# Will this change to a Trainium2 kernel pass its check?

The kernel runs 3 model parts in a row (swinl, fnetl, tinyllama) on the 8 cores of one Trainium2 chip. It is written with Tile and Bass and kept as a source tree under src/, which a build step joins into one file. The check builds it, runs it in the instruction-level simulator with the race detector on, and compares the outputs with a reference. The source before the change passes.

## The change

~~~diff
--- a/src/schedule.py
+++ b/src/schedule.py
@@ -123,7 +123,7 @@
         fourier.send(k, a)
     tokens.add(k, "yf", 2, 3, 6)
     tokens.first(k, 2, 3, 6, tokens.nothing, tokens.nothing, lambda: tokens.begin_first(k, 0, 2, 2))
-    k.stream.pieces(3, k.at["yf2"])
+    k.stream.pieces(3, k.at["yf2_sent"])
     tokens.send_transposed(k, "xT2", "x1hi", "xT2", 2, 3, 7, k.dve)
     tokens.low_part(k, 2)
     k.stream.pieces(6, k.at["xT2_sent"])
@@ -144,7 +144,7 @@
     for a in range(2):
         tokens.low_part(k, a)
     tokens.begin_second(k, 2, 3, 6)
-    mlp.send_parts(k, k.at["red2_2"])
+    k.stream.pieces(2, k.at["red2_2"])
     tokens.add(k, "red2_", 2, 3, 6)
     tokens.second_statistics(k, 2, 3, 6, tokens.nothing, lambda: mlp.critical_rows(k, 0, 0), lambda: mlp.critical_rows(k, 1, 1))
     tokens.second(k, 2, 3, 6)
@@ -155,6 +155,7 @@
     inputs.scale(k, 6)
     gate_up.fold(k, 2, 3)
     fnetl_mlp.up(k, "xT01", (2, 3))
+    mlp.send_parts(k, k.at["z"])
 def tinyllama(k):
     inputs.sort(k)
     for a in range(2):
@@ -162,9 +163,7 @@
         gate_up.matmuls(k, (a,))
         for n in range(2):
             fnetl_mlp.down_half(k, a, 0, n, 6 + n)
-        fnetl_mlp.send(k, a, k.at["z"])
-    mlp.finish(k, 2, k.at["y0c0"], k.at["y0c1"])
-    mlp.send_rows(k)
+        fnetl_mlp.send(k, a)
     gate_up.fold(k, 6, 7)
     gate_up.matmuls(k, (2, 3))
     inputs.rows(k, 7)
@@ -179,13 +178,15 @@
     gate_up.transpose(k, 1, 4)
     down.residual(k, (3,))
     down.first_half(k, (3,))
+    mlp.finish(k, 2, k.at["y0c0"], k.at["y0c1"])
+    mlp.send_rows(k)
+    tokens.begin_second(k, 0, 2, 5)
+    tokens.add(k, "red2_", 0, 2, 5)
+    tokens.second_statistics(k, 0, 2, 5)
+    tokens.second(k, 0, 2, 5)
     down.second_half(k)
-    tokens.begin_second(k, 0, 2, 2)
-    tokens.add(k, "red2_", 0, 2, 2)
-    tokens.second_statistics(k, 0, 2, 2)
-    tokens.second(k, 0, 2, 2)
+    for a in range(2):
+        tokens.send_rows(k, a)
     k.rank = k.nc.sync.partition_id()
     down.sums(k)
-    for a in range(2):
-        tokens.send_rows(k, a)
 
~~~

## Review

The diff moves mlp.send_parts, mlp.finish, mlp.send_rows and the second token block in src/schedule.py. What are the lines in which the moved calls stand?

~~~text
$ cat -n src/schedule.py | sed -n '139,195p'
139	    fnetl_mlp.send(k, 2)
140	    tokens.first(k, 0, 2, 2, tokens.nothing, tokens.nothing, lambda: [mlp.down(k, "e", 0, n, n, k.act) for n in range(2)])
141	    mlp.down(k, "e", 1, 0, 0, k.act)
142	    tokens.send_transposed(k, "xT01", "x1hi", "xT01", 0, 2, 7, k.dve)
143	    mlp.down(k, "e", 1, 1, 1, k.act)
144	    for a in range(2):
145	        tokens.low_part(k, a)
146	    tokens.begin_second(k, 2, 3, 6)
147	    mlp.send_parts(k, k.at["red2_2"])
148	    tokens.add(k, "red2_", 2, 3, 6)
149	    tokens.second_statistics(k, 2, 3, 6, tokens.nothing, lambda: mlp.critical_rows(k, 0, 0), lambda: mlp.critical_rows(k, 1, 1))
150	    tokens.second(k, 2, 3, 6)
151	    warm(k, 2, 7, hot(k))
152	    tokens.send_transposed(k, "z", "y1o", "xT2", 2, 3, 7, k.dve)
153	    k.stream.until("w_dn3_3", k.at["z_sent"])
154	    inputs.squares(k)
155	    inputs.scale(k, 6)
156	    gate_up.fold(k, 2, 3)
157	    fnetl_mlp.up(k, "xT01", (2, 3))
158	def tinyllama(k):
159	    inputs.sort(k)
160	    for a in range(2):
161	        gate_up.fold(k, 4 + a)
162	        gate_up.matmuls(k, (a,))
163	        for n in range(2):
164	            fnetl_mlp.down_half(k, a, 0, n, 6 + n)
165	        fnetl_mlp.send(k, a, k.at["z"])
166	    mlp.finish(k, 2, k.at["y0c0"], k.at["y0c1"])
167	    mlp.send_rows(k)
168	    gate_up.fold(k, 6, 7)
169	    gate_up.matmuls(k, (2, 3))
170	    inputs.rows(k, 7)
171	    gate_up.matmuls(k, (4, 5))
172	    gate_up.matmuls(k, (6, 7), (0,))
173	    gate_up.silu(k, 0)
174	    gate_up.matmuls(k, (6, 7), (1,))
175	    gate_up.silu(k, 1)
176	    gate_up.transpose(k, 0, 1)
177	    down.residual(k, (0, 1, 2))
178	    down.first_half(k, (0, 1, 2))
179	    gate_up.transpose(k, 1, 4)
180	    down.residual(k, (3,))
181	    down.first_half(k, (3,))
182	    down.second_half(k)
183	    tokens.begin_second(k, 0, 2, 2)
184	    tokens.add(k, "red2_", 0, 2, 2)
185	    tokens.second_statistics(k, 0, 2, 2)
186	    tokens.second(k, 0, 2, 2)
187	    k.rank = k.nc.sync.partition_id()
188	    down.sums(k)
189	    for a in range(2):
190	        tokens.send_rows(k, a)
~~~

Lines 139 to 190 showed the whole tail: the change moves mlp.send_parts to after fnetl_mlp.up, drops the z wait in fnetl_mlp.send, and uses bank argument 5. Where are these functions and marks defined?

~~~text
$ grep -rnE 'def (send_parts|finish|send_rows|send|begin_second|add|second_statistics|second|down_half|critical_rows|pieces|until|up|second_half|first_half|sums|send_transposed|residual|begin_first|transpose|first|low_part)\(|_sent|red2_|"z"|y0c' src
src/swinl/mix.py:14:def transpose(k, m, bank):
src/swinl/ln_mid.py:52:def send(k, name, *after):
src/swinl/mlp.py:7:def up(k, batch, banks):
src/swinl/mlp.py:54:def send_parts(k, *after):
src/swinl/mlp.py:56:def finish(k, b0, *after):
src/swinl/mlp.py:68:def critical_rows(k, n, bank):
src/swinl/mlp.py:78:    k.at[f"y0c{n}"] = copy(k, k.act, t["y0"][64:128, 384 * n : 384 * n + 384], out[64:128, :])
src/swinl/mlp.py:79:    k.give([k.at[f"y0c{n}"]], bank)
src/swinl/mlp.py:80:def send_rows(k):
src/swinl/mlp.py:82:    to_rank0(k, "y0g", lambda r: [(rows[r], k.t["y0"][:])], [(rows[0], k.t["y0"][:])], *(k.at[f"{name}{n}"] for name in ("y0_", "y0c") for n in range(2)))
src/swinl/attention.py:49:def transpose(k, p, j):
src/swinl/oproj.py:7:def add(k, m):
src/swinl/oproj.py:21:def residual(k):
src/schedule.py:77:    k.stream.pieces(3, k.at["mix_got2_sent"], k.at["x_got_sent"])
src/schedule.py:100:    k.stream.pieces(2, k.at["h2cg"], k.at["x1_1"], *(k.at[f"mix_got{m}_sent"] for m in range(3)))
src/schedule.py:110:    k.stream.pieces(2, k.at["redc2_sent"])
src/schedule.py:129:    k.stream.pieces(6, k.at["xT2_sent"])
src/schedule.py:147:    mlp.send_parts(k, k.at["red2_2"])
src/schedule.py:148:    tokens.add(k, "red2_", 2, 3, 6)
src/schedule.py:152:    tokens.send_transposed(k, "z", "y1o", "xT2", 2, 3, 7, k.dve)
src/schedule.py:153:    k.stream.until("w_dn3_3", k.at["z_sent"])
src/schedule.py:165:        fnetl_mlp.send(k, a, k.at["z"])
src/schedule.py:166:    mlp.finish(k, 2, k.at["y0c0"], k.at["y0c1"])
src/schedule.py:184:    tokens.add(k, "red2_", 0, 2, 2)
src/common/norm.py:7:def finish(k, st, mv, eps, m):
src/common/stream.py:8:    def add(self, loads):
src/common/stream.py:18:    def until(self, last, *after):
src/common/stream.py:22:    def pieces(self, n, *after):
src/common/consts.py:21:def first(k):
src/common/exchange.py:4:    def send(self, name, dst, src, *after, **form):
src/common/exchange.py:11:        k.at[name + "_sent"] = sent, k.nc.gpsimd.remote_dma_broadcast_local_sem_inc
src/common/exchange.py:12:        k.sent.append(k.at[name + "_sent"])
src/common/gather.py:8:    got, sent = k.tc.alloc_semaphore(f"{name}_got", fresh=True), k.tc.alloc_semaphore(f"{name}_sent")
src/tinyllama/down.py:5:def residual(k, chunks):
src/tinyllama/down.py:17:def first_half(k, chunks):
src/tinyllama/down.py:21:def second_half(k):
src/tinyllama/down.py:32:def sums(k):
src/tinyllama/inputs.py:14:    k.dve.wait(k.at["z"], k.at["v_red2_2"])
src/tinyllama/gate_up.py:36:def transpose(k, c, b):
src/fnetl/tokens.py:11:def begin_first(k, lo, hi, bank):
(61 lines in all)
~~~

The grep placed send_parts, finish, critical_rows and send_rows in src/swinl/mlp.py and inputs.py line 14 waits for z. What does src/swinl/mlp.py move, read and write in these functions?

~~~text
$ cat -n src/swinl/mlp.py | sed -n '1,80p'
1	from src.common.gather import to_rank0
2	from src.common.lanes import copy
3	from src.common.types import ACT, OP
4	from src.swinl.config import BATCHES, HIDDEN_TILES
5	from src.swinl.ln_in import col
6	from src.swinl.ln_mid import normalized
7	def up(k, batch, banks):
8	    nc, t = k.nc, k.t
9	    lo, hi = BATCHES[batch]
10	    h, w = normalized(k, batch, True), t["w_up1"][:].rearrange("p k (c m) -> p k m c", m=HIDDEN_TILES)
11	    k.pe.wait(k.at["w_up1"], k.at["h2cg" if batch == "c" else "h2deg"])
12	    for m in range(HIDDEN_TILES):
13	        k.take(banks[m])
14	        out = k.arena.bank(banks[m])[:, : 128 * (hi - lo)]
15	        for kt in range(6):
16	            inst = nc.tensor.matmul(out, lhsT=w[:, kt, m, :], rhs=h[:, :, kt, :], start=kt == 0, stop=kt == 5)
17	        gelu(k, batch, m, out, k.pe.mark(inst), banks[m])
18	def gelu(k, batch, m, out, ready, bank):
19	    blocks = BATCHES[batch][1] - BATCHES[batch][0]
20	    k.act.wait(ready)
21	    dst = k.t["hid" + batch][:, m].rearrange("p a (r b) -> p r a b", b=16)
22	    src = out.rearrange("p (r a b) -> p r a b", a=blocks, b=16)
23	    k.at[f"hid{batch}{m}"] = k.act.mark(k.nc.scalar.activation(dst, src, ACT.Gelu_apprx_tanh, bias=col(k, "b_up", m)))
24	    k.give([k.at[f"hid{batch}{m}"]], bank)
25	def down(k, batch, i, n, bank, lane, *after):
26	    nc, t = k.nc, k.t
27	    g, c = BATCHES[batch][0] + i, slice(384 * n, 384 * n + 384)
28	    k.pe.wait(k.at["w_dn1"], *(k.at[f"hid{batch}{m}"] for m in range(HIDDEN_TILES)))
29	    k.take(bank)
30	    out = k.arena.bank(bank)[:, :384]
31	    for m in range(HIDDEN_TILES):
32	        inst = nc.tensor.matmul(out, lhsT=t["hid" + batch][:, m, i, :], rhs=t["w_dn1"][:, m, c], start=m == 0, stop=m == 2)
33	    lane.wait(k.pe.mark(inst), *after)
34	    done = copy(k, lane, t["part5"][:, g, c], out)
35	    k.give([done], bank)
36	    k.at.setdefault(f"part5_{g}", []).append(done)
37	def down_channels(k, banks):
38	    nc, t = k.nc, k.t
39	    k.pe.wait(k.at["w_dn1"], *(k.at[f"hidc{m}"] for m in range(HIDDEN_TILES)))
40	    done = []
41	    for j in range(6):
42	        b = banks[j % len(banks)]
43	        k.take(b)
44	        out = k.arena.bank(b)[:, :384]
45	        for m in range(HIDDEN_TILES):
46	            inst = nc.tensor.matmul(out, lhsT=t["w_dn1"][:, m, 128 * j : 128 * j + 128], rhs=t["hidc"][:, m].rearrange("p a r -> p (a r)"), start=m == 0, stop=m == 2)
47	        lane = (k.dve, k.act)[j % 2]
48	        lane.wait(k.pe.mark(inst))
49	        done.append(copy(k, lane, t["partc"][:, j, :], out))
50	        k.give(done[-1:], b)
51	        if j % 2:
52	            dst, src = (t[name][:, j - 1 : j + 1, :].rearrange("p k r -> p (k r)") for name in ("redc", "partc"))
53	            k.exchange.send(f"redc{j // 2}", dst, src, done[-2:], rearrange="R (S b) f -> S (R b) f")
54	def send_parts(k, *after):
55	    k.exchange.send("red5", k.t["red5"][:], k.t["part5"][:], *(k.at[f"part5_{g}"] for g in range(5)), *after, rearrange="R (S b) g c -> S (R b) g c")
56	def finish(k, b0, *after):
57	    nc, t = k.nc, k.t
58	    k.take(b0, b0 + 1)
59	    k.pe.wait(k.at["red5"], k.at["consts"])
60	    for n in range(2):
61	        c, out = slice(384 * n, 384 * n + 384), k.arena.bank(b0 + n)[:80, :384]
62	        for g in range(5):
63	            at = 128 - 16 * g
64	            inst = nc.tensor.matmul(out, lhsT=t["wsel"][:, at : at + 80], rhs=t["red5"][:, g, c], start=g == 0, stop=g == 4)
65	        k.dve.wait(k.pe.mark(inst), k.at["x1b"], *after)
66	        k.at[f"y0_{n}"] = k.dve.mark(nc.vector.tensor_tensor(out=t["y0"][:80, c], in0=out, in1=t["x1"][:80, c], op=OP.add))
67	        k.give([k.at[f"y0_{n}"]], b0 + n)
68	def critical_rows(k, n, bank):
69	    nc, t = k.nc, k.t
70	    k.take(bank)
71	    k.pe.wait(k.at["xrow"], k.at["consts"])
72	    out = k.arena.bank(bank)[:, :384]
73	    for a in range(3):
74	        at = 128 - 16 * (5 + a)
75	        x = t["xrow"][:, a].rearrange("b r (j c) -> b j r c", c=16)[:, 3 * n : 3 * n + 3]
76	        inst = nc.tensor.matmul(out, lhsT=t["wsel"][:16, at : at + 128], rhs=x, start=a == 0, stop=a == 2)
77	    k.act.wait(k.pe.mark(inst))
78	    k.at[f"y0c{n}"] = copy(k, k.act, t["y0"][64:128, 384 * n : 384 * n + 384], out[64:128, :])
79	    k.give([k.at[f"y0c{n}"]], bank)
80	def send_rows(k):
~~~

The grep also placed begin_first in src/fnetl/tokens.py, with begin_second and send_transposed likely there. Which banks, tiles and engines do the token functions use, and what does begin_second do with its third argument?

~~~text
$ cat -n src/fnetl/tokens.py | sed -n '1,80p'
1	from src.common import norm
2	from src.common.lanes import copy
3	from src.common.types import BF16, OP
4	def window(k, h):
5	    return k.t["wsel"][:, 128 - 16 * h : 256 - 16 * h]
6	def columns(k, lo, hi, bank):
7	    n, ap = hi - lo, k.arena.bank(bank)
8	    return ap[:, : 128 * n], ap[:, 128 * n : 130 * n], ap[:, 130 * n : 131 * n]
9	def eps(k, lo, hi, bank):
10	    k.nc.tensor.matmul(columns(k, lo, hi, bank)[1], lhsT=k.t["ones_f"][:], rhs=k.t["eps_row"][:, : 2 * (hi - lo)], start=False, stop=False, skip_group_check=True)
11	def begin_first(k, lo, hi, bank):
12	    nc, t = k.nc, k.t
13	    k.take(bank)
14	    k.pe.wait(k.at["xrow"], k.at["consts"], k.at["mean8"], k.at["eps_row"])
15	    x = t["xrow"][:, lo:hi].rearrange("b a r (j c) -> b j a r c", c=16)
16	    for h in range(8):
17	        nc.tensor.matmul(columns(k, lo, hi, bank)[0], lhsT=window(k, h)[:16], rhs=x[:, h], start=h == 0, stop=False, skip_group_check=True)
18	    eps(k, lo, hi, bank)
19	def begin_second(k, lo, hi, bank):
20	    nc, t = k.nc, k.t
21	    k.take(bank)
22	    k.pe.wait(k.at["rows2"], *(k.at[f"{name}{a}"] for name in ("x1hi", "x1lo") for a in range(lo, hi)))
23	    v = columns(k, lo, hi, bank)[0]
24	    nc.tensor.matmul(v, lhsT=t["blk8"][:], rhs=t["rows2"][:, 4, :].unsqueeze(1).to_broadcast([8, hi - lo, 128]), start=True, stop=False, skip_group_check=True)
25	    for name in ("x1hi", "x1lo"):
26	        nc.tensor.matmul(v, lhsT=t["ident"][:], rhs=t[name][:, lo:hi, :], start=False, stop=False, skip_group_check=True)
27	    eps(k, lo, hi, bank)
28	def add(k, name, lo, hi, bank):
29	    nc, t = k.nc, k.t
30	    k.pe.wait(*(k.at[f"{name}{a}"] for a in range(lo, hi)))
31	    for h in range(8):
32	        inst = nc.tensor.matmul(columns(k, lo, hi, bank)[0], lhsT=window(k, h), rhs=t["red2"][:, lo:hi, 128 * h : 128 * h + 128], start=False, stop=h == 7, skip_group_check=True)
33	    k.at[f"v_{name}{lo}"] = k.pe.mark(inst)
34	def nothing():
35	    pass
36	def statistics(k, name, lo, hi, bank, meanwhile):
37	    nc, t, n = k.nc, k.t, hi - lo
38	    tiles, token, deviation = columns(k, lo, hi, bank)
39	    mv = t["mv3"][:, lo:hi, :]
40	    k.dve.wait(k.at[f"v_{name}{lo}"], k.at["gains"])
41	    for i in range(n):
42	        m = k.dve.mark(nc.vector.bn_stats(out=t["st3"][:, lo + i, :], in_=tiles[:, 128 * i : 128 * i + 128]))
43	    k.dve.wait(m)
44	    for i in range(n):
45	        m = k.dve.mark(nc.vector.bn_aggr(out=mv[:, i, 0:2], in_=t["st3"][:, lo + i, :]))
46	    meanwhile[0]()
47	    k.pe.wait(m)
48	    m = k.pe.mark(nc.tensor.matmul(deviation, lhsT=t["dev8"][:], rhs=mv[:, :, 0], start=False, stop=True, skip_group_check=True))
49	    k.dve.wait(m)
50	    for i in range(n):
51	        d = deviation[:, i : i + 1]
52	        m = k.dve.mark(nc.vector.scalar_tensor_tensor(out=mv[:, i, 1:2], in0=d, scalar=d, in1=mv[:, i, 1:2], op0=OP.mult, op1=OP.add))
53	    meanwhile[1]()
54	    k.pe.wait(m)
55	    m = k.pe.mark(nc.tensor.matmul(token, lhsT=t["mean8"][:], rhs=mv[:, :, 0:2], start=False, stop=True, skip_group_check=True))
56	    meanwhile[2]()
57	    k.dve.wait(m)
58	    m = k.at[f"mean_{name}{lo}"] = k.dve.mark(nc.vector.tensor_copy(mv[:, :, 2:4], token.rearrange("p (a c) -> p a c", c=2)))
59	    k.at[f"rstd_{name}{lo}"] = norm.rsqrt(k, mv[:, :, 5], mv[:, :, 3], m)
60	def normalize(k, name, lo, hi, bank, i, out):
61	    nc, t = k.nc, k.t
62	    tiles = columns(k, lo, hi, bank)[0].rearrange("p (a c) -> p a c", c=128)
63	    k.dve.wait(k.at[f"mean_{name}{lo}"])
64	    for a in range(lo, hi):
65	        m = k.dve.mark(nc.vector.scalar_tensor_tensor(out=t["t1"][:, a, :], in0=tiles[:, a - lo], scalar=t["mv3"][:, a, 2:3], in1=t["gains"][:, i, :], op0=OP.subtract, op1=OP.mult))
66	    k.give([m], bank)
67	    k.dve.wait(m, k.at[f"rstd_{name}{lo}"])
68	    for a in range(lo, hi):
69	        k.at[f"{out}{a}"] = k.dve.mark(nc.vector.scalar_tensor_tensor(out=t[out][:, a, :], in0=t["t1"][:, a, :], scalar=t["mv3"][:, a, 5:6], in1=t["gains"][:, i + 1, :], op0=OP.mult, op1=OP.add))
70	def first(k, lo, hi, bank, *meanwhile):
71	    statistics(k, "yf", lo, hi, bank, meanwhile or (nothing,) * 3)
72	    normalize(k, "yf", lo, hi, bank, 0, "x1hi")
73	def second_statistics(k, lo, hi, bank, *meanwhile):
74	    statistics(k, "red2_", lo, hi, bank, meanwhile or (nothing,) * 3)
75	def second(k, lo, hi, bank):
76	    normalize(k, "red2_", lo, hi, bank, 2, "y1o")
77	def low_part(k, a):
78	    nc, t = k.nc, k.t
79	    m = k.dve.mark(nc.vector.scalar_tensor_tensor(out=t["x1f"][:, a, :], in0=t["t1"][:, a, :], scalar=t["mv3"][:, a, 5:6], in1=t["gains"][:, 1, :], op0=OP.mult, op1=OP.add))
80	    k.dve.wait(m, k.at[f"x1hi{a}"])
~~~

tokens.py lines 1 to 80 showed begin_second taking its bank before waiting, but left open who stands in src/fnetl besides it. Which files and definitions make up src/fnetl, with fnetl_mlp.send and down_half among them?

~~~text
$ grep -rnE '^def |exchange\.send|stream\.|\.take\(|\.give\(' src/fnetl
src/fnetl/tokens.py:4:def window(k, h):
src/fnetl/tokens.py:6:def columns(k, lo, hi, bank):
src/fnetl/tokens.py:9:def eps(k, lo, hi, bank):
src/fnetl/tokens.py:11:def begin_first(k, lo, hi, bank):
src/fnetl/tokens.py:13:    k.take(bank)
src/fnetl/tokens.py:19:def begin_second(k, lo, hi, bank):
src/fnetl/tokens.py:21:    k.take(bank)
src/fnetl/tokens.py:28:def add(k, name, lo, hi, bank):
src/fnetl/tokens.py:34:def nothing():
src/fnetl/tokens.py:36:def statistics(k, name, lo, hi, bank, meanwhile):
src/fnetl/tokens.py:60:def normalize(k, name, lo, hi, bank, i, out):
src/fnetl/tokens.py:66:    k.give([m], bank)
src/fnetl/tokens.py:70:def first(k, lo, hi, bank, *meanwhile):
src/fnetl/tokens.py:73:def second_statistics(k, lo, hi, bank, *meanwhile):
src/fnetl/tokens.py:75:def second(k, lo, hi, bank):
src/fnetl/tokens.py:77:def low_part(k, a):
src/fnetl/tokens.py:82:def send_transposed(k, name, src, dst, lo, hi, bank, lane):
src/fnetl/tokens.py:84:    k.take(bank)
src/fnetl/tokens.py:92:    k.give([done], bank)
src/fnetl/tokens.py:94:    k.exchange.send(name, to.rearrange("p r a c -> p r (a c)") if hi - lo > 1 else to, own, done, repeat="R p f -> S p R f")
src/fnetl/tokens.py:95:def send_rows(k, a):
src/fnetl/tokens.py:97:    k.exchange.send(f"y1g{a}", dst, k.t["y1o"][:, a, :], k.at[f"y1o{a}"], repeat="R (h b) c -> S (R b) h c", sizes={"h": 8})
src/fnetl/tables.py:3:def transpose(k, banks):
src/fnetl/tables.py:7:        k.take(b)
src/fnetl/tables.py:20:        k.give([k.at[f"tT{a}"]], b)
src/fnetl/tables.py:21:def spread(k, b):
src/fnetl/tables.py:23:    k.take(b)
src/fnetl/tables.py:28:    k.give([k.at["gains"]], b)
src/fnetl/mlp.py:4:def up(k, name, banks):
src/fnetl/mlp.py:11:        k.take(b)
src/fnetl/mlp.py:18:        k.give([k.at[f"hid2_{blocks.start}_{m}"]], b)
src/fnetl/mlp.py:19:def down(k, a, lo, b0, lanes):
src/fnetl/mlp.py:21:    k.take(b0, b0 + 1)
src/fnetl/mlp.py:34:        k.give([done[n]], b0 + n)
src/fnetl/mlp.py:36:def down_half(k, a, lo, n, bank):
src/fnetl/mlp.py:38:    k.take(bank)
src/fnetl/mlp.py:45:    k.give([done], bank)
src/fnetl/mlp.py:47:def send(k, a, *after):
src/fnetl/mlp.py:49:    k.exchange.send(f"red2_{a}", t["red2"][:, a, :], t["part2"][:, a, :], k.at[f"part2_{a}"], *after, rearrange="R (S b) f -> S (R b) f")
src/fnetl/loads.py:4:def stream_tables(k):
(59 lines in all)
~~~

The exchange module was named by the first grep as the place where a sent mark is kept. What does src/common/exchange.py wait for, and how are got and sent semaphores allocated?

~~~text
$ cat -n src/common/exchange.py | sed -n '1,50p'
1	class Exchange:
2	    def __init__(self, k):
3	        self.k, self.n = k, 0
4	    def send(self, name, dst, src, *after, **form):
5	        k, tc = self.k, self.k.tc
6	        got, sent = tc.alloc_semaphore(f"got_{self.n}", fresh=True), tc.alloc_semaphore(f"sent_{self.n}")
7	        self.n += 1
8	        k.pool.wait(*after)
9	        i = k.nc.gpsimd.remote_dma_broadcast_einops(dst, src, remote_sem=got, local_sem=sent, **form)
10	        k.at[name] = got, i.ins.remote_sem_inc()
11	        k.at[name + "_sent"] = sent, k.nc.gpsimd.remote_dma_broadcast_local_sem_inc
12	        k.sent.append(k.at[name + "_sent"])
~~~

exchange.py lines 8 and 11 showed the pool waits and the sent marks; red5 memory stays open. The change moves mlp.finish behind gate_up.transpose. Hazards: a write over red5 before mlp.finish, bank 5 held. What does src/tinyllama/gate_up.py write, and on which waits?

~~~text
$ cat -n src/tinyllama/gate_up.py | sed -n '1,53p'
1	from src.common.types import ACT, BF16, OP
2	from src.tinyllama.config import CHUNKS
3	BANKS = ((0, 1), (4, 5))
4	def fold(k, *tiles):
5	    nc, w, g = k.nc, k.t["w_gu"], k.t["g_col"]
6	    for kt in tiles:
7	        lo, hi, ready = w[:, :, kt, :], w[:, :, 8 + kt, :], (k.at[f"w_gate{kt}"], k.at[f"w_up{kt}"], k.at["g_col"])
8	        k.act.wait(*ready)
9	        scaled = k.act.mark(nc.scalar.activation(hi, hi, ACT.Identity, scale=g[:, 8 + kt : 9 + kt]))
10	        k.dve.wait(*ready)
11	        k.dve.wait(k.dve.mark(nc.vector.tensor_scalar_mul(lo, lo, g[:, kt : kt + 1])), scaled)
12	        k.at[f"w_gu{kt}"] = k.dve.mark(nc.vector.tensor_tensor(out=lo, in0=lo, in1=hi, op=OP.add))
13	def matmuls(k, tiles, chunks=(0, 1)):
14	    nc, t = k.nc, k.t
15	    for c in chunks:
16	        if tiles[0] == 0:
17	            k.take(*BANKS[c])
18	    for kt in tiles:
19	        k.pe.wait(k.at[f"zT{kt}"], k.at[f"w_gu{kt}"])
20	        for c in chunks:
21	            lo, hi = CHUNKS[c]
22	            for i, b in enumerate(BANKS[c]):
23	                inst = nc.tensor.matmul(k.arena.bank(b)[:, : hi - lo], lhsT=t["zT"][:, kt, :], rhs=t["w_gu"][:, i, kt, lo:hi], start=kt == 0, stop=kt == 7)
24	            if kt == 7:
25	                k.at[f"gu{c}"] = k.pe.mark(inst)
26	def silu(k, c):
27	    nc, t = k.nc, k.t
28	    lo, hi = CHUNKS[c]
29	    g, u = (k.arena.bank(b)[:, : hi - lo] for b in BANKS[c])
30	    th, gated = t["th"][:, lo:hi], t["gated"][:, lo:hi]
31	    k.act.wait(k.at[f"gu{c}"], k.at["rms"])
32	    k.dve.wait(k.act.mark(nc.scalar.activation(th, g, ACT.Tanh, scale=t["rms"][:, 0:1])), k.at["rms"])
33	    k.dve.then(nc.vector.scalar_tensor_tensor(out=gated, in0=th, scalar=1.0, in1=g, op0=OP.add, op1=OP.mult))
34	    k.at[f"hid3_{c}"] = k.dve.mark(nc.vector.scalar_tensor_tensor(out=t["hid3"][:, lo:hi], in0=u, scalar=t["rms"][:, 1:2], in1=gated, op0=OP.mult, op1=OP.mult))
35	    k.give([k.at[f"hid3_{c}"]], *BANKS[c])
36	def transpose(k, c, b):
37	    nc, t = k.nc, k.t
38	    lo, hi = CHUNKS[c]
39	    k.take(b)
40	    k.pe.wait(k.at[f"hid3_{c}"])
41	    pt = k.arena.bank(b, dtype=BF16)[:, :384].rearrange("p (k c) -> p k c", c=128)
42	    for j in range(3):
43	        at = lo + 128 * j
44	        w = min(128, hi - at)
45	        inst = nc.tensor.transpose(pt[:w, j, :], t["hid3"][:, at : at + w], t["ident"][:])
46	    k.act.wait(k.pe.mark(inst))
47	    if c == 0:
48	        done = k.act.mark(nc.scalar.copy(t["hidT3"][:, :3, :], pt))
49	    else:
50	        nc.scalar.copy(t["hidT3"][:, 3:5, :], pt[:, :2, :])
51	        done = k.act.mark(nc.scalar.copy(t["hidT3"][:64, 5, :], pt[:64, 2, :]))
52	    k.at[f"hidT3_{c}"] = done
53	    k.give([done], b)
~~~

The banks held over the moved calls stay open beside hidT3 and red5. Which banks do residual, first_half and second_half in src/tinyllama/down.py take and when are they given?

~~~text
$ cat -n src/tinyllama/down.py | sed -n '1,47p'
1	from src.common.lanes import copy
2	from src.tinyllama.config import HID_TILES
3	BANKS = (6, 7, 0, 1)
4	SUMS = (4, 5)
5	def residual(k, chunks):
6	    t = k.t
7	    k.take(*(BANKS[n] for n in chunks))
8	    k.pe.wait(k.at["z_rows"], k.at["eighth"])
9	    for n in chunks:
10	        k.nc.tensor.matmul(k.arena.bank(BANKS[n]), lhsT=t["eighth"][:], rhs=t["z_rows"][:, 512 * (n % 2) : 512 * (n % 2) + 512], start=True, stop=False)
11	def part(k, n, tiles):
12	    nc, t = k.nc, k.t
13	    for m in tiles:
14	        w = 64 if m == HID_TILES - 1 else 128
15	        inst = nc.tensor.matmul(k.arena.bank(BANKS[n]), lhsT=t["hidT3"][:w, m, :], rhs=t["w_dn3"][:w, m, 512 * n : 512 * n + 512], start=False, stop=m == HID_TILES - 1)
16	    return inst
17	def first_half(k, chunks):
18	    k.pe.wait(k.at["hidT3_0"], k.at["w_dn3_0"], k.at["w_dn3_1"])
19	    for n in chunks:
20	        part(k, n, range(3))
21	def second_half(k):
22	    t = k.t
23	    k.pe.wait(k.at["hidT3_1"], *(k.at[f"w_dn3_{i}"] for i in range(4)))
24	    for n in range(4):
25	        m = k.pe.mark(part(k, n, range(3, HID_TILES)))
26	        lane, c = (k.dve, k.act)[n % 2], slice(512 * n, 512 * n + 512)
27	        lane.wait(m)
28	        bank = k.arena.bank(BANKS[n])
29	        done = copy(k, lane, t["part3"][:, c], bank)
30	        k.give([done], BANKS[n])
31	        k.exchange.send(f"red3_{n}", t["red3"][:, c], t["part3"][32:, c], done, rearrange="R (S b) f -> S (R b) f")
32	def sums(k):
33	    nc, t = k.nc, k.t
34	    k.take(*SUMS)
35	    halves, done = [k.arena.bank(b)[:48, :256] for b in SUMS], []
36	    for n in range(4):
37	        k.pe.wait(k.at[f"red3_{n}"])
38	        for i, y in enumerate(halves):
39	            at = 512 * n + 256 * i
40	            inst = nc.tensor.matmul(y, lhsT=t["wsel12"][:, 36 - 12 * n : 84 - 12 * n], rhs=t["red3"][:, at : at + 256], start=n == 0, stop=n == 3)
41	            if n == 3:
42	                done.append(k.pe.mark(inst))
43	    for i, lane in enumerate((k.dve, k.act)):
44	        lane.wait(done[i])
45	        done[i] = copy(k, lane, t["y2"][:, 256 * i : 256 * i + 256], halves[i])
46	        k.give([done[i]], SUMS[i])
47	    k.exchange.send("y2g", t["y2g"][32:], t["y2"][:], done, repeat="R (n b) f -> S (R b) n f", sizes={"n": 4})
~~~

gate_up.py lines 47 to 51 have the scalar engine write hidT3, without a wait on red5; in down.py second_half gives banks 6, 7, 0 and 1, and sums takes and gives 4 and 5. Does src/tinyllama/inputs.py send anything that is ordered with the arrival of red5?

~~~text
$ cat -n src/tinyllama/inputs.py | sed -n '1,45p'
1	from src.common import norm
2	from src.common.types import ACT, BF16, OP
3	from src.tinyllama.config import EPS
4	def gain(k, bank):
5	    nc, t = k.nc, k.t
6	    k.take(bank)
7	    k.pe.wait(k.at["g_rows"], k.at["ident"])
8	    pt = k.arena.bank(bank, dtype=BF16)[:, :16]
9	    k.dve.wait(k.pe.mark(nc.tensor.transpose(pt, t["g_rows"][:], t["ident"][:16, :16])))
10	    k.at["g_col"] = k.dve.mark(nc.vector.tensor_copy(t["g_col"][:], pt))
11	    k.give([k.at["g_col"]], bank)
12	def sort(k):
13	    nc, t = k.nc, k.t
14	    k.dve.wait(k.at["z"], k.at["v_red2_2"])
15	    for h in range(8):
16	        src = t["xT2"][:, :, 16 * h : 16 * h + 16]
17	        k.at[f"zT{h}"] = k.dve.mark(nc.vector.tensor_copy(t["zT"][:, h, :].rearrange("p (r b) -> p r b", b=16), src))
18	def rows(k, bank):
19	    nc, t = k.nc, k.t
20	    k.take(bank)
21	    k.pe.wait(k.at["zT7"])
22	    out = k.arena.bank(bank, dtype=BF16)
23	    for h in range(8):
24	        inst = nc.tensor.transpose(out[:, 128 * h : 128 * h + 128], t["zT"][:, h, :], t["ident"][:])
25	    k.act.wait(k.pe.mark(inst))
26	    k.at["z_rows"] = k.act.mark(nc.scalar.copy(t["z_rows"][:], out))
27	    k.give([k.at["z_rows"]], bank)
28	def squares(k):
29	    k.act.wait(k.at["y1o2"])
30	    k.at["squares"] = k.act.mark(k.nc.scalar.activation(k.t["square"][:], k.t["y1o"][:, 2, :], ACT.Square, accum_out=k.t["ms"][:, 0:1]))
31	def scale(k, bank):
32	    nc, t = k.nc, k.t
33	    ms, own = t["ms"], t["rms_own"]
34	    k.take(bank)
35	    k.pe.wait(k.at["squares"])
36	    out = k.arena.bank(bank)[:, :1]
37	    m = k.pe.mark(nc.tensor.matmul(out, lhsT=t["mean8"][:], rhs=ms[:, 0:1], start=True, stop=True))
38	    k.dve.wait(m)
39	    m = k.dve.mark(nc.vector.tensor_scalar(out=ms[:, 1:2], in0=out, scalar1=1.0 / 128, scalar2=EPS, op0=OP.mult, op1=OP.add))
40	    k.give([m], bank)
41	    r = norm.rsqrt(k, ms[:, 2:3], ms[:, 1:2], m)
42	    k.dve.wait(r)
43	    k.dve.then(nc.vector.tensor_scalar_mul(own[:, 0:1], ms[:, 2:3], 0.5))
44	    m = k.dve.mark(nc.vector.tensor_tensor(out=own[:, 1:2], in0=ms[:, 2:3], in1=own[:, 0:1], op=OP.mult))
45	    k.exchange.send("rms", t["rms"][:], own[:16, :], m, repeat="R b f -> S (R b) f")
~~~

inputs.py line 45 sends rms before line 158 of the changed schedule, so its arrival does not order red5. Where red5 and hidT3 lie, and whether another wait on red5 precedes hidT3, stays open. Which lines of the whole source tree name red5, hidT3 or h2deg?

~~~text
$ grep -rnE 'red5|hidT3|h2deg' src
src/swinl/mlp.py:11:    k.pe.wait(k.at["w_up1"], k.at["h2cg" if batch == "c" else "h2deg"])
src/swinl/mlp.py:55:    k.exchange.send("red5", k.t["red5"][:], k.t["part5"][:], *(k.at[f"part5_{g}"] for g in range(5)), *after, rearrange="R (S b) g c -> S (R b) g c")
src/swinl/mlp.py:59:    k.pe.wait(k.at["red5"], k.at["consts"])
src/swinl/mlp.py:64:            inst = nc.tensor.matmul(out, lhsT=t["wsel"][:, at : at + 80], rhs=t["red5"][:, g, c], start=g == 0, stop=g == 4)
src/swinl/plan.py:45:    ("h2deg", "w_in", 0, [128, 8, 480], BF16),
src/swinl/plan.py:46:    ("red5", "w_in", 0, [128, 5, 768], BF16),
src/tinyllama/down.py:15:        inst = nc.tensor.matmul(k.arena.bank(BANKS[n]), lhsT=t["hidT3"][:w, m, :], rhs=t["w_dn3"][:w, m, 512 * n : 512 * n + 512], start=False, stop=m == HID_TILES - 1)
src/tinyllama/down.py:18:    k.pe.wait(k.at["hidT3_0"], k.at["w_dn3_0"], k.at["w_dn3_1"])
src/tinyllama/down.py:23:    k.pe.wait(k.at["hidT3_1"], *(k.at[f"w_dn3_{i}"] for i in range(4)))
src/tinyllama/plan.py:14:    ("hidT3", "w_in", 4608, [128, 6, 128], BF16),
src/tinyllama/gate_up.py:48:        done = k.act.mark(nc.scalar.copy(t["hidT3"][:, :3, :], pt))
src/tinyllama/gate_up.py:50:        nc.scalar.copy(t["hidT3"][:, 3:5, :], pt[:, :2, :])
src/tinyllama/gate_up.py:51:        done = k.act.mark(nc.scalar.copy(t["hidT3"][:64, 5, :], pt[:64, 2, :]))
src/tinyllama/gate_up.py:52:    k.at[f"hidT3_{c}"] = done
~~~

The grep showed mlp.py line 59 as the sole wait on red5 in src, and src/fnetl/mlp.py shows send waiting on part2 plus its arguments. red5 spans w_in 0 to 7680 and hidT3 4608 to 6144. Does the run report the scalar engine's copies into hidT3 against the red5 landings?

## Verdict

1. The change sends red5 after z, moves mlp.finish behind gate_up.transpose and first_half, moves the second token block to bank 5 ahead of second_half, and alters one stream wait.
2. Placement: red5 is w_in 0 to 7680, five groups of 768 x 2 = 1536 bytes; group 3 is 4608 to 6144. hidT3 starts at 4608 and has 6 x 128 x 2 = 1536 bytes, exactly group 3.
3. Before, the PE queue met red5 (swinl/mlp.py 59) and read it in finish ahead of the transposes. The scalar engine waits for a transpose (gate_up.py 46) before writing hidT3, so it was ordered after the landings and reads.
4. Now both transposes precede finish. Line 59 is the sole wait on red5 in src. The rms wait in silu does not cover it: rms is sent ahead of red5. The remote writes and the scalar copies (lines 48 to 51) have no order; finish would also read hidT3 bytes as group 3.
5. Bank 5: silu gives it, second gives it before sums takes it; closed. Dropped z in fnetl_mlp.send: send_parts waits for z earlier on the pool queue; closed.
6. The heaviest risk is step 4: the detector likely reports it before wrong values are compared.

Forecast: data race.

## The check

~~~text
tile_stack_swinl_fnetl_tinyllama.py: 37 modules, 1573 lines
E   concourse.bass_interp.WorkerRaceCondition: Worker process crashed during simulation: 1 (exit code 1), 2 (exit code 1), 3 (exit code 1), 4 (exit code 1), 5 (exit code 1), 6 (exit code 1), 7 (exit code 1), 8 (exit code 1)
E   Worker 1 raised bass_rust.RaceCondition: Multi-core race on timed_kernel/hidT3_195: prior op issued by core 1, current op issued by core 0 (detected on core 0)
E   WRITE(timed_kernel/hidT3_195) without proper synchronization with prior op WRITE(timed_kernel/red5_151) that updates got_19 to 2, but this WRITE only waited on got_19 >= 0.
E   Prior Instruction I-1647 :  PL RemoteDMABroadcastHostgenTriggerAnt wait:S[got_17]>=16 out=[dt.bfloat16@timed_kernel/red5_151_set:[[3840, 128], [1, 3840]]] in=[dt.bfloat16@timed_kernel/part5_153_set:[[3840, 128], [1, 3840]]] contiguous_bytes=7680 remote_sem=167 remote_sem_name=got_19 local_sem_update=SyncUpdate(sync_type='semaphore', id=168, ant_name='sent_19', update_mode='sem-add-imm', update_value=16, update_reg=None) src_stride_d=4194304 src_stride_i=262144 src_stride_j=0 dst_stride_s=4194304 dst_stride_i=262144 dst_stride_j=0 dim_i=16 dim_j=1 dst_shared=False cce=0 cce_dtype=0 replica_group_size=8 port_peer_only=False  layer=timed_kernel
E   Current Instruction I-1800 : ACT TensorCopy wait:S[pe_lane]>=119 out=[dt.bfloat16@timed_kernel/hidT3_195_set:[[768, 128], [1, 384]]] in=[dt.bfloat16@arena_psum_set+1024:[[8192, 128], [1, 384]]]  update:S[act_lane]++1 layer=timed_kernel
E   Prior WRITE AP: PhysicalAccessPattern(ap=[[3840, 16], [1, 3840]], offset=61440, dtype=dt.bfloat16, dynamic_ap_info=None, memref='timed_kernel/red5_151', memsetref='timed_kernel/red5_151_set', shape_register=None, bass_ap=None)
E   Current WRITE AP: PhysicalAccessPattern(ap=[[768, 128], [1, 384]], offset=0, dtype=dt.bfloat16, dynamic_ap_info=None, memref='timed_kernel/hidT3_195', memsetref='timed_kernel/hidT3_195_set', shape_register=None, bass_ap=None)
E   Shadow view of prior WRITE:1326
E   Shadow view of current WRITE:1421
E   Prior Instruction Traceback:
E     File "test_sim_stack_swinl_fnetl_tinyllama.py", line 1161, in test_tile_stack_swinl_fnetl_tinyllama
E       _rtest()
E     File "test_sim_stack_swinl_fnetl_tinyllama.py", line 867, in test_tile_stack_swinl_fnetl_tinyllama
E       _ret = tile_stack_swinl_fnetl_tinyllama_kernel(tc, ins, outs)
E     File "src/main.py:6, in tile_stack_swinl_fnetl_tinyllama_kernel
E       schedule__run(tc, ins, outs)
E     File "src/schedule.py:28, in schedule__run
E       schedule__fnetl(k)
E     File "src/schedule.py:158, in schedule__fnetl
E       swinl_mlp__send_parts(k, k.at["z"])
E     File "src/swinl/mlp.py:55, in swinl_mlp__send_parts
E       k.exchange.send("red5", k.t["red5"][:], k.t["part5"][:], *(k.at[f"part5_{g}"] for g in range(5)), *after, rearrange="R (S b) g c -> S (R b) g c")
E     File "src/common/exchange.py:9, in send
E       i = k.nc.gpsimd.remote_dma_broadcast_einops(dst, src, remote_sem=got, local_sem=sent, **form)
E     File "concourse/bass.py", line 830, in remote_dma_broadcast_einops
E   Current Instruction Traceback:
E     File "test_sim_stack_swinl_fnetl_tinyllama.py", line 1161, in test_tile_stack_swinl_fnetl_tinyllama
E       _rtest()
E     File "test_sim_stack_swinl_fnetl_tinyllama.py", line 867, in test_tile_stack_swinl_fnetl_tinyllama
E       _ret = tile_stack_swinl_fnetl_tinyllama_kernel(tc, ins, outs)
E     File "src/main.py:6, in tile_stack_swinl_fnetl_tinyllama_kernel
E       schedule__run(tc, ins, outs)
E     File "src/schedule.py:29, in schedule__run
E       schedule__tinyllama(k)
E     File "src/schedule.py:175, in schedule__tinyllama
E       tinyllama_gate_up__transpose(k, 0, 1)
E     File "src/tinyllama/gate_up.py:48, in tinyllama_gate_up__transpose
E       done = k.act.mark(nc.scalar.copy(t["hidT3"][:, :3, :], pt))
E   caused by RuntimeError: in instruction I-1800: OpDebugInfo(OpDebugInfoData { op_name: None, tensorizer_id: None, filename: Some("tile_stack_swinl_fnetl_tinyllama.py"), lineno: Some(1262), bass_funcname: Some("tinyllama_gate_up__transpose"), kernel_name: Some("test_tile_stack_swinl_fnetl_tinyllama:timed_kernel"), 
E   (The other workers' errors are in this exception's `raised`, and on stderr.)
1 failed
~~~

## Finding the cause

The run named the first hidT3 copy, instruction I-1800, against the red5 broadcast on got_19. Moving hidT3 off red5 keeps the later finish; which tiles does the whole of src place in zone w_in?

~~~text
$ grep -rnE '"w_in"|hidd|"w_k"' src
src/swinl/plan.py:4:    ("w_q", "w_in", 0, [128, 6, 384], BF16),
src/swinl/plan.py:5:    ("w_k", "w_in", 4608, [128, 6, 384], BF16),
src/swinl/plan.py:6:    ("w_v", "w_in", 9216, [128, 6, 384], BF16),
src/swinl/plan.py:7:    ("vtab", "w_in", 13824, [128, 3, 480], BF16),
src/swinl/plan.py:22:    ("xw", "w_in", 16704, [128, 2, 768], BF16),
src/swinl/plan.py:23:    ("p", "w_in", 19776, [128, 2, 4, 256], BF16),
src/swinl/plan.py:45:    ("h2deg", "w_in", 0, [128, 8, 480], BF16),
src/swinl/plan.py:46:    ("red5", "w_in", 0, [128, 5, 768], BF16),
src/swinl/plan.py:47:    ("hidd", "w_in", 7680, [128, 3, 3, 128], BF16),
src/swinl/plan.py:48:    ("part5", "w_in", 9984, [128, 5, 768], BF16),
src/swinl/qkv.py:28:    k.at[f"k_mm{m}"] = project(k, "w_k", m, k.arena.bank(bank)[:, :256], k.at["w_k"])
src/common/arena.py:4:    "w_in": 24576,
src/tinyllama/plan.py:14:    ("hidT3", "w_in", 4608, [128, 6, 128], BF16),
src/tinyllama/plan.py:16:    ("y2", "w_in", 21248, [48, 512], BF16),
src/fnetl/plan.py:23:    ("x1f", "w_in", 19200, [128, 3, 128], F32),
~~~

Moving hidT3 leaves finish and the y0 rows later on the engines; which marks do the stores wait for, and does src/stores.py name hidT3?

~~~text
$ grep -rnE . src/stores.py
1:ARRIVALS = {
2:    "y0g": ("y0g", "y0g_own"),
3:    "z_rows": ("z_rows",),
4:    "y1g": ("y1g0", "y1g1"),
5:    "y2g": ("y2g",),
6:}
7:def arrivals(k):
8:    return {name: [k.at[m] for m in marks] for name, marks in ARRIVALS.items()}
9:def run(k, outs):
10:    t, (y0, y1, y2) = k.t, outs
11:    k.nc.sync.dma_start(out=y1[256:, :], in_=t["z_rows"][:], cond=k.rank == 0)
12:    k.nc.sync.dma_start(out=y0[:, :], in_=k.dram["y0g"][:, :768], cond=k.rank == 0)
13:    k.nc.sync.dma_start(out=y2.rearrange("t (n c) -> t n c", n=4), in_=t["y2g"][32:], cond=k.rank == 0)
14:    k.nc.sync.dma_start(out=y1[:256, :].rearrange("(a p) c -> p a c", p=128), in_=t["y1g"][:], cond=k.rank == 0)
~~~

A free slot for hidT3 is to be judged against writers of hidd and against w_k; which lines read or load w_k and use the name hid with a batch letter?

~~~text
$ grep -rnE '"hid" \+|w_k|w_q|BATCHES =' src/swinl
src/swinl/config.py:4:BATCHES = {"c": (5, 8), "d": (2, 5), "e": (0, 2)}
src/swinl/mlp.py:21:    dst = k.t["hid" + batch][:, m].rearrange("p a (r b) -> p r a b", b=16)
src/swinl/mlp.py:32:        inst = nc.tensor.matmul(out, lhsT=t["hid" + batch][:, m, i, :], rhs=t["w_dn1"][:, m, c], start=m == 0, stop=m == 2)
src/swinl/plan.py:4:    ("w_q", "w_in", 0, [128, 6, 384], BF16),
src/swinl/plan.py:5:    ("w_k", "w_in", 4608, [128, 6, 384], BF16),
src/swinl/attention.py:97:    warm(k, 2, 5, k.t["w_q"][:].rearrange("p k c -> p (k c)")[:, :512])
src/swinl/qkv.py:15:    k.at[f"q_mm{m}"] = project(k, "w_q", m, k.arena.bank(bank)[:, :256], k.at["w_q"])
src/swinl/qkv.py:28:    k.at[f"k_mm{m}"] = project(k, "w_k", m, k.arena.bank(bank)[:, :256], k.at["w_k"])
~~~

The greps showed the w_in tiles of src: hidd at 7680, last read by mlp.down for batch d, part5 from 9984; stores.py showed a list of marks and stores that read other buffers, no hidT3. Does hidT3, placed over the dead hidd at 7680, free the changed order from the reported race?

The message names WRITE(hidT3) by the scalar engine (I-1800, gate_up.py line 48) against the red5 broadcast of core 1 (mlp.py line 55), with no wait on got_19. red5 takes w_in bytes 0 to 7680, that is 5 x 768 x 2; hidT3 takes 4608 to 6144, which is group 3. The sole wait on red5 stands in mlp.finish. Formerly finish came ahead of gate_up.transpose on the tensor engine, and the scalar copy waits for that engine. The change moved finish and mlp.send_rows behind both transposes in tinyllama, so the copy meets no order and would also destroy group 3 before finish reads it. Bytes 7680 to 9216 hold hidd, whose readers in mlp.down for batch d precede the transposes on the tensor engine.

~~~diff
--- a/src/tinyllama/plan.py
+++ b/src/tinyllama/plan.py
@@ -11,7 +11,7 @@
     ("zT", "w_dft", 17408, [128, 8, 128], BF16),
     ("th", "w_dft", 4096, [128, 704], F32),
     ("hid3", "w_dft", 6912, [128, 704], BF16),
-    ("hidT3", "w_in", 4608, [128, 6, 128], BF16),
+    ("hidT3", "w_in", 7680, [128, 6, 128], BF16),
     ("part3", "x2", 23392, [128, 2048], BF16),
     ("y2", "w_in", 21248, [48, 512], BF16),
     ("gated", "w_dft", 8704, [128, 704], F32),
~~~

The race between hidT3 and red5 should go away, since hidT3 then ends at 9216, between red5 (ending at 7680) and part5 (starting at 9984). The scalar copies are ordered after the tensor engine's reads of hidd. The check likely passes; a further race in the moved second token block is the remaining doubt.

~~~text
tile_stack_swinl_fnetl_tinyllama.py: 37 modules, 1573 lines
Relative error of output 0 in the simulator: 4.289e-03
Relative error of output 1 in the simulator: 5.456e-03
Relative error of output 2 in the simulator: 6.962e-03
1 passed
~~~

## Why

In src/tinyllama/plan.py hidT3 lay at w_in bytes 4608 to 6144, inside red5 (0 to 7680, src/swinl/plan.py). The change moved mlp.finish, where the tensor engine waits for red5, behind both gate_up.transpose calls, for which the scalar engine's hidT3 copies wait. The copy at gate_up.py line 48 then had no order with the red5 broadcast on got_19, and the run raised RaceCondition on those two writes. Moving hidT3 alone, to 7680, made the check pass with the later calls kept; the runs do not separate the later mlp.send_parts from the later mlp.finish. Across these versions, the check passed when finish preceded the transposes on the tensor engine or when hidT3 shared no bytes with red5, and failed when bytes were shared and finish came after the transposes.

Read before the verdict: src/schedule.py:139-195, src/swinl/mlp.py:1-80, src/fnetl/tokens.py:1-80, src/common/exchange.py:1-50, src/tinyllama/gate_up.py:1-53, src/tinyllama/down.py:1-47, src/tinyllama/inputs.py:1-45.
